# Will this change to a Trainium2 kernel pass its check?

The kernel runs 3 model parts in a row (pe, gru, lumina) on the 8 cores of one Trainium2 chip. It is written with Tile and Bass and kept as a source tree under src/, which a build step joins into one file. The check builds it, runs it in the instruction-level simulator with the race detector on, and compares the outputs with a reference. The source before the change passes.

## The change

~~~diff
--- a/src/common/norm.py
+++ b/src/common/norm.py
@@ -41,4 +41,22 @@
     k.act.after(k.dve, m)
     marks = [(line, affine(k, line, out[:, i], c[:, i], gain(i), bias(i))) for i, line in ((i, (k.dve, k.act)[i % 2]) for i in range(chunks))]
     return marks[-2:]
+def short_norm(k, x_mark, x, xb, c, sq, ln, rstd, chunks, n, width, eps, banks, out, gain, bias, idle):
+    nc, sb = k.nc, k.sb
+    wide = lambda column: column.unsqueeze(2).broadcast_to([P, chunks, n])
+    row = lambda ap: ap.unsqueeze(1).broadcast_to([P, chunks, n])
+    total = sums(k, [(xb[:, i], k.dve, x_mark - 1) for i in range(chunks)], banks[0], n)
+    idle(0)
+    k.dve.after(k.pe, total)
+    k.dve.after(k.dve, x_mark)
+    centred = k.dve.chain(nc.vector.scalar_tensor_tensor(out=c, in0=row(sb.bank(banks[0])[:, 0:n]), scalar=-1.0 / width, in1=x, op0=ALU.mult, op1=ALU.add))
+    k.act.after(k.dve, centred)
+    squared = k.act.mark(nc.scalar.activation(out=sq, in_=c, func=ACT.Square))
+    total = sums(k, [(sq[:, i], k.act, squared) for i in range(chunks)], banks[1], n)
+    idle(1)
+    m = root(k, banks[1], n, total, width, eps, ln, rstd)
+    k.dve.chain(nc.vector.tensor_mul(c, c, wide(gain)))
+    k.dve.after(k.act, m)
+    k.dve.chain(nc.vector.tensor_mul(c, c, row(rstd)))
+    return k.dve.mark(nc.vector.tensor_add(out, c, wide(bias)))
 
--- a/src/lumina/output.py
+++ b/src/lumina/output.py
@@ -30,16 +30,13 @@
     twice = sb.l_xT[:, :, :].rearrange("p c t -> p (c t)").unsqueeze(1).broadcast_to([P, 2, XC * OWN])
     x2 = sb.l_x2[:, :, :].rearrange("p (two c) t -> p two (c t)", two=2)
     k.dve.after(k.act, x_mark)
+    k.dve.mark(nc.vector.tensor_tensor(out=sb.l_x2b[:, :, :].rearrange("p (two c) t -> p two (c t)", two=2), in0=x2, in1=twice, op=ALU.add))
     x2_mark = k.dve.mark(nc.vector.tensor_tensor(out=x2, in0=x2, in1=twice, op=ALU.add))
-    k.act.after(k.dve, x2_mark)
-    copied = k.act.mark(nc.scalar.copy(sb.l_x2b[:, :, :], sb.l_x2[:, :, :]))
-    h2 = norm.feature_norm(
-        k, sb.l_x2[:, :, :], x2_mark, [(sb.l_x2b[:, i], k.act, copied) for i in range(KC)], sb.l_c[:, :, :], sb.l_sq2[:, :, :], sb.l_rstd[:, 1], sb.l_rstd[:, 0],
-        KC, OWN, WIDTH, sb.k_eps[:, 1:2], BANKS_NORM, sb.l_h2[:, :, :], lambda i: sb.l_g2[:, i : i + 1], lambda i: mod.vector(k, SHIFT_M, i),
-        lambda i: warm(k, BANK_SPARE, (4, 6)[i]),
+    h2 = norm.short_norm(
+        k, x2_mark, sb.l_x2[:, :, :], sb.l_x2b[:, :, :], sb.l_c[:, :, :], sb.l_sq2[:, :, :], sb.l_rstd[:, 1], sb.l_rstd[:, 0], KC, OWN, WIDTH,
+        sb.k_eps[:, 1:2], BANKS_NORM, sb.l_h2[:, :, :], sb.l_g2[:, :], mod.vector(k, SHIFT_M, 0, KC), lambda i: warm(k, BANK_SPARE, (3, 5)[i]),
     )
-    for line, mark in h2:
-        k.pool.after(line, mark)
+    k.pool.after(k.dve, h2)
     k.x.gather("h2", sb.l_h2all[:, :, :, :].rearrange("p r c t -> p r (c t)"), sb.l_h2[:, :, :].rearrange("p c t -> p (c t)"), (k.pool, "att"))
     warm(k, BANK_SPARE, 16)
     return x2_mark
--- a/src/schedule.py
+++ b/src/schedule.py
@@ -19,6 +19,7 @@
         g, late, early = gru.run(k, entry)
         x = enter.norm_and_send(k, g, late)
         wide, narrow = mlp.rows(k, y)
+        k.x.arrived(k.pool, "nall")
         y0.send(k, 0, 128, sb.pe_y0n[:, 0], (k.act, wide))
         y0.send(k, 128, 32, sb.pe_y0n[0:32, 1], (k.dve, narrow))
         y1.send(k, 64, 32, sb.g_y1[0:32, 1], (k.act, late))
@@ -33,6 +34,7 @@
     with passage(k, "middle", plan.MIDDLE_USE):
         x2 = lumina.middle(k, x)
         sent = k.x.sent
+        k.x.arrived(k.sp, "h2")
     y0.store(k, k.outs[0], 10, 0)
     with passage(k, "tail", plan.TAIL_USE, (y2,)):
         rows = mlp_of_lumina.run(k, x2, sent)
~~~

## Review

The diff adds short_norm to src/common/norm.py, which calls sums and root and uses k.act.after and k.dve.chain. What do sums, root and the existing feature_norm in that file wait for, and which operands do they take?

~~~text
$ cat -n src/common/norm.py | sed -n '1,45p'
1	from src.common.names import ACT, ALU, P
2	def affine(k, line, out, x, scale, shift):
3	    if line is k.act:
4	        return line.mark(k.nc.scalar.activation(out=out, in_=x, func=ACT.Identity, scale=scale, bias=shift))
5	    return line.mark(k.nc.vector.tensor_scalar(out=out, in0=x, scalar1=scale, scalar2=shift, op0=ALU.mult, op1=ALU.add))
6	def sums(k, parts, bank, n):
7	    ps = k.sb.bank(bank)[:, 0:n]
8	    for i, (part, line, mark) in enumerate(parts):
9	        k.pe.after(line, mark)
10	        inst = k.nc.tensor.matmul(ps, lhsT=k.sb.k_ones[:, :], rhs=part, start=(i == 0), stop=(i == len(parts) - 1))
11	    return k.pe.mark(inst)
12	def root(k, bank, n, mark, width, eps, ln, rstd):
13	    nc = k.nc
14	    k.act.after(k.pe, mark)
15	    m = k.act.mark(nc.scalar.activation(out=ln, in_=k.sb.bank(bank)[:, 0:n], func=ACT.Ln, scale=1.0 / width, bias=eps))
16	    k.act.after(k.act, m)
17	    m = k.act.mark(nc.scalar.activation(out=rstd, in_=ln, func=ACT.Exp, scale=-0.5))
18	    return m
19	def feature_norm(k, x, x_mark, parts, c, sq, ln, rstd, chunks, n, width, eps, banks, out, gain, bias, idle=None):
20	    nc, sb = k.nc, k.sb
21	    total = sums(k, parts, banks[0], n)
22	    mean = sb.bank(banks[0])[:, 0:n].unsqueeze(1).broadcast_to([P, chunks, n])
23	    k.dve.after(k.pe, total)
24	    k.dve.after(k.dve, x_mark)
25	    centred = k.dve.mark(nc.vector.scalar_tensor_tensor(out=c, in0=mean, scalar=-1.0 / width, in1=x, op0=ALU.mult, op1=ALU.add))
26	    if idle:
27	        idle(0)
28	    k.act.after(k.dve, centred)
29	    half = chunks // 2
30	    squares = []
31	    for a, b in ((0, half), (half, chunks)):
32	        m = k.act.mark(nc.scalar.activation(out=sq[:, a:b], in_=c[:, a:b], func=ACT.Square))
33	        squares += [(sq[:, i], k.act, m) for i in range(a, b)]
34	    total = sums(k, squares, banks[1], n)
35	    if idle:
36	        idle(1)
37	    m = root(k, banks[1], n, total, width, eps, ln, rstd)
38	    k.dve.after(k.act, m)
39	    k.dve.after(k.dve, centred)
40	    m = k.dve.chain(nc.vector.tensor_mul(c, c, rstd.unsqueeze(1).broadcast_to([P, chunks, n])))
41	    k.act.after(k.dve, m)
42	    marks = [(line, affine(k, line, out[:, i], c[:, i], gain(i), bias(i))) for i, line in ((i, (k.dve, k.act)[i % 2]) for i in range(chunks))]
43	    return marks[-2:]
~~~

Lines 1 to 43 show that sums waits for each part's mark, root waits for the matmul mark, and line 41 passes the result of chain from line 40 on as a mark. Where are chain, mark and after defined, and where does src/ define bank, vector and arrived, which the diff also calls?

~~~text
$ grep -rnE 'def (chain|mark|after|bank|vector|arrived|gather|warm|passage|send|store)\b' src
src/common/warm.py:1:def warm(k, bank, count):
src/common/arena.py:31:    def bank(self, first, count=1):
src/common/sections.py:5:def passage(k, name, uses, rows=()):
src/common/lines.py:7:    def mark(self, inst):
src/common/lines.py:11:    def chain(self, inst):
src/common/lines.py:15:    def after(self, line, value):
src/common/results.py:8:    def send(self, k, at, n, src, *ready):
src/common/results.py:14:    def arrived(self, k, line):
src/common/results.py:19:    def store(self, k, out, blocks, first):
src/common/exchange.py:6:    def send(self, key, dst, src, behind=None, **pattern):
src/common/exchange.py:14:    def gather(self, key, dst, src, behind=None):
src/common/exchange.py:18:    def arrived(self, line, key):
src/lumina/mod.py:5:def vector(k, which, c=0, count=1):
src/lumina/mod.py:31:def send(k, mark, past):
~~~

The grep placed chain at line 11, mark at line 7 and after at line 15 of src/common/lines.py. Does chain make its engine wait for the completion of the instruction at once, and what does after emit when the line waits on itself?

~~~text
$ cat -n src/common/lines.py | sed -n '1,40p'
1	class Line:
2	    def __init__(self, tc, engine, name):
3	        self.e, self.name = engine, name
4	        self.sem = tc.alloc_semaphore(f"line_{name}")
5	        self.n = 0
6	        self.seen = {}
7	    def mark(self, inst):
8	        inst.then_inc(self.sem, 1)
9	        self.n += 1
10	        return self.n
11	    def chain(self, inst):
12	        value = self.mark(inst)
13	        self.after(self, value)
14	        return value
15	    def after(self, line, value):
16	        if value and self.seen.get(line.name, 0) < value:
17	            self.e.wait_ge(line.sem, value)
18	            self.seen[line.name] = value
19	class Batch:
20	    def __init__(self, tc, name):
21	        self.name, self.sem, self.n = name, tc.alloc_semaphore(f"batch_{name}"), 0
22	    def load(self, engine, out, in_):
23	        engine.dma_start(out=out, in_=in_).then_inc(self.sem, 16)
24	        self.n += 16
25	        return self
26	    def done(self, line):
27	        if line.seen.get(self.name, 0) < self.n:
28	            line.e.wait_ge(self.sem, self.n)
29	            line.seen[self.name] = self.n
~~~

The grep placed send, gather and arrived in src/common/exchange.py at lines 6, 14 and 18. Which semaphore does arrived wait on, is the awaited value or a clear stored by key, and what does it do when called twice or on another engine?

~~~text
$ cat -n src/common/exchange.py | sed -n '1,50p'
1	class Exchange:
2	    def __init__(self, tc, nc):
3	        self.tc, self.nc = tc, nc
4	        self.left, self.sent = tc.alloc_semaphore("exchange_left"), 0
5	        self.came = {}
6	    def send(self, key, dst, src, behind=None, **pattern):
7	        if behind:
8	            self.arrived(*behind)
9	        sem = self.tc.alloc_semaphore(f"came_{key}")
10	        self.nc.gpsimd.remote_dma_broadcast_einops(dst, src, sem, self.left, **pattern)
11	        self.sent += self.nc.gpsimd.remote_dma_broadcast_local_sem_inc
12	        self.came[key] = (sem, 16)
13	        return self.sent
14	    def gather(self, key, dst, src, behind=None):
15	        return self.send(key, dst, src, behind, repeat="R p f -> S p R f")
16	    def scatter(self, key, dst, src, behind=None):
17	        return self.send(key, dst, src, behind, rearrange="R p S f -> S p R f")
18	    def arrived(self, line, key):
19	        sem, value = self.came[key]
20	        if line.seen.get(key, 0) < value:
21	            line.e.wait_ge(sem, value)
22	            line.seen[key] = value
23	    def departed(self, line, sent):
24	        if line.seen.get("left", 0) < sent:
25	            line.e.wait_ge(self.left, sent)
26	            line.seen["left"] = sent
~~~

Lines 11 to 14 of lines.py make chain wait on its own line's mark; exchange.py lines 12 and 18 to 22 make arrived a plain wait_ge of 16, seen once per line and key. Hazards: Square on Act against the gain multiply on DVE over c; Pool blocked on nall; SP blocked on h2; bytes of l_x2b. In which order does the schedule place these waits?

~~~text
$ cat -n src/schedule.py | sed -n '1,60p'
1	from concourse import mybir
2	from src.common.results import Rows
3	from src.common.sections import passage, trunk
4	from src.gru import layer as gru
5	from src.lumina import enter, plan
6	from src.lumina import layer as lumina
7	from src.lumina import mlp as mlp_of_lumina
8	from src.pe import layer as pe
9	from src.pe import mlp
10	def run(k):
11	    with k.tc.manual_schedule(engines={mybir.EngineType.SP}):
12	        stages(k)
13	def stages(k):
14	    sb = k.sb
15	    y0, y1, y2 = Rows(k, "y0", 160, 1024), Rows(k, "y1", 96, 768), Rows(k, "y2", 32, 1536)
16	    with trunk(k, "trunk"):
17	        y, entry = pe.run(k)
18	        angles = lumina.Angles(k)
19	        g, late, early = gru.run(k, entry)
20	        x = enter.norm_and_send(k, g, late)
21	        wide, narrow = mlp.rows(k, y)
22	        y0.send(k, 0, 128, sb.pe_y0n[:, 0], (k.act, wide))
23	        y0.send(k, 128, 32, sb.pe_y0n[0:32, 1], (k.dve, narrow))
24	        y1.send(k, 64, 32, sb.g_y1[0:32, 1], (k.act, late))
25	        y1.send(k, 0, 64, sb.g_y1[0:64, 0], (k.act, early()))
26	        angles.make(k)
27	    with passage(k, "heads", plan.HEADS_USE, (y0, y1)):
28	        lumina.prefetch_late(k)
29	        lumina.heads(k, angles.mark)
30	        y1.arrived(k, k.sp)
31	        y0.arrived(k, k.sp)
32	    y1.store(k, k.outs[1], 6, 0)
33	    with passage(k, "middle", plan.MIDDLE_USE):
34	        x2 = lumina.middle(k, x)
35	        sent = k.x.sent
36	    y0.store(k, k.outs[0], 10, 0)
37	    with passage(k, "tail", plan.TAIL_USE, (y2,)):
38	        rows = mlp_of_lumina.run(k, x2, sent)
39	        y2.send(k, 0, 32, sb.l_yn[:, :], *rows)
40	        k.x.departed(k.pool, k.x.sent)
41	        y2.arrived(k, k.sp)
42	    y2.store(k, k.outs[2], 2, 0)
~~~

The schedule shows SP under manual_schedule at line 11, y0.store right after the new SP wait, and y0.send and angles.make after the new Pool wait. Does passage in src/common/sections.py, named at line 3, synchronise engines by itself, or does it leave order to the kernel's marks?

~~~text
$ cat -n src/common/sections.py | sed -n '1,60p'
1	from contextlib import contextmanager
2	def trunk(k, name):
3	    return k.tc.tile_critical(name=name)
4	@contextmanager
5	def passage(k, name, uses, rows=()):
6	    fin = k.tc.alloc_semaphore(f"fin_{name}")
7	    lines = (k.pe, k.act, k.dve, k.pool, k.sp)
8	    done = {(fin, len(lines)): k.sb.whole(uses)}
9	    done |= {(r.got, 1): [r.buf[:, :, :]] for r in rows}
10	    with k.tc.tile_critical(name=name, done=done):
11	        yield
12	        for line in lines:
13	            line.after(line, line.n)
14	            line.e.nop().then_inc(fin, 1)
~~~

Sections.py lines 10 to 14 show passage as one tile_critical with a nop per engine at its end, so marks seem to carry the inner order. Where are l_c, l_x2b, l_x2, l_g2, l_sq2 and l_h2 placed and used, and who sends and awaits nall and h2?

~~~text
$ grep -rnE '\bl_(c|x2b|x2|g2|sq2|h2|rstd)\b|"(nall|h2|att)"|MIDDLE_USE|BANKS_NORM|BANK_SPARE =|short_norm|feature_norm' src
src/pe/output.py:5:BANKS_NORM = (4, 5)
src/pe/output.py:46:    return norm.feature_norm(
src/pe/output.py:48:        sb.k_eps[:, 0:1], BANKS_NORM, sb.pe_h2[:, :, :], lambda i: vectors.col(k, "pe_g_m", i), lambda i: vectors.col(k, "pe_b_m", i), idle,
src/pe/project.py:4:BANK_Q, BANK_K, BANKS_TURN, BANK_V, BANK_SPARE = 2, 3, (4, 5), 6, 7
src/pe/plan.py:10:    ("w_dn_tail", W_DN + DN_HEAD * 2048, (P, 32 - DN_HEAD, 1024), BF, "att", "down"),
src/pe/plan.py:18:    ("pe_qa", A0 + 29184, (P, 2, 1280), BF, "start", "att"),
src/pe/plan.py:19:    ("pe_ka", A0 + 34304, (P, 2, 1280), BF, "start", "att"),
src/pe/plan.py:20:    ("pe_va", A0 + 39424, (P, 10, 256), BF, "start", "att"),
src/pe/plan.py:27:    ("pe_PT0", A0, (P, 10, 512), BF, "att", "att"),
src/pe/plan.py:28:    ("pe_PT1", A0 + 10240, (P, 10, 512), BF, "att", "att"),
src/pe/plan.py:29:    ("pe_m2", A0 + 20480, (P, 2, 4, 2), F32, "att", "att"),
src/pe/plan.py:30:    ("pe_m1", A0 + 20608, (P, 2, 4), BF, "att", "att"),
src/pe/plan.py:31:    ("pe_ln", A0 + 20672, (P, 512), F32, "att", "att"),
src/pe/plan.py:32:    ("pe_rl", A0 + 22720, (P, 512), F32, "att", "att"),
src/pe/plan.py:33:    ("pe_mix", A0 + 24768, (P, 8, 160), BF, "att", "wo"),
src/pe/plan.py:34:    ("pe_xo", A0 + 44544, (P, 2, 1024), BF, "att", "att"),
src/pe/plan.py:35:    ("pe_xT", A0 + 52224, (P, 8, 160), BF, "att", "wo"),
src/gru/steps.py:5:BANKS_A, BANKS_B, BANK_SPARE = (0, 1), (2, 3), 7
src/schedule.py:33:    with passage(k, "middle", plan.MIDDLE_USE):
src/common/norm.py:19:def feature_norm(k, x, x_mark, parts, c, sq, ln, rstd, chunks, n, width, eps, banks, out, gain, bias, idle=None):
src/common/arena.py:4:STAGES = ("start", "qkv", "att", "wo", "up", "down", "gru", "gru_out", "l_in", "l_qkv", "l_att", "l_wo", "l_ff", "l_down", "end")
src/common/vectors.py:16:    ("v_rows", 1792, (P, P), BF, "start", "att"),
src/lumina/output.py:6:BANKS, BANK_SUM, BANKS_NORM, BANK_SPARE = (0, 1, 2, 6), 7, (3, 4), 5
src/lumina/output.py:22:    reduce.exchange(k, "att", spreads, "nall")
src/lumina/output.py:26:    att, mark = reduce.total(k, "att", BANK_SUM, [])
src/lumina/output.py:29:    k.dve.chain(nc.vector.tensor_mul(sb.l_x2[:, :, :], att, gate))
src/lumina/output.py:31:    x2 = sb.l_x2[:, :, :].rearrange("p (two c) t -> p two (c t)", two=2)
src/lumina/output.py:35:    copied = k.act.mark(nc.scalar.copy(sb.l_x2b[:, :, :], sb.l_x2[:, :, :]))
src/lumina/output.py:36:    h2 = norm.feature_norm(
src/lumina/output.py:37:        k, sb.l_x2[:, :, :], x2_mark, [(sb.l_x2b[:, i], k.act, copied) for i in range(KC)], sb.l_c[:, :, :], sb.l_sq2[:, :, :], sb.l_rstd[:, 1], sb.l_rstd[:, 0],
src/lumina/output.py:38:        KC, OWN, WIDTH, sb.k_eps[:, 1:2], BANKS_NORM, sb.l_h2[:, :, :], lambda i: sb.l_g2[:, i : i + 1], lambda i: mod.vector(k, SHIFT_M, i),
src/lumina/output.py:43:    k.x.gather("h2", sb.l_h2all[:, :, :, :].rearrange("p r c t -> p r (c t)"), sb.l_h2[:, :, :].rearrange("p c t -> p (c t)"), (k.pool, "att"))
src/lumina/layer.py:4:BANK_SPARE = 7
src/lumina/layer.py:9:    k.x.arrived(k.sp, "nall")
src/lumina/mlp.py:8:    k.x.arrived(k.pe, "h2")
src/lumina/mlp.py:39:    reduce.exchange(k, "ff", spreads, "h2")
src/lumina/mlp.py:45:    y = k.dve.mark(nc.vector.tensor_add(sb.l_y[:, :, :], sb.l_c2[:, :, :], sb.l_x2[:, :, :]))
src/lumina/plan.py:11:    ("l_w_mod1", 4096, (P, 12, 256), BF, "att", "wo"),
src/lumina/plan.py:20:    ("l_g2", 3712, (P, 12), F32, "start", "end"),
src/lumina/plan.py:49:    ("l_x2", V0 + 18432, (P, 12, 32), F32, "l_wo", "l_down"),
(52 lines in all)
~~~

The grep put the old call at src/lumina/output.py from line 36 on, the h2 gather at line 43, and l_g2 and l_x2 in src/lumina/plan.py lines 20 and 49; the list stopped at 40 of 52. What lies around the norm in output.py, and what waits on Act or DVE before the gain multiply?

~~~text
$ cat -n src/lumina/output.py | sed -n '1,48p'
1	from src.common import norm
2	from src.common.names import ALU, P
3	from src.common.warm import warm
4	from src.lumina import mod, reduce
5	from src.lumina.config import GATE_A, KC, OWN, SHIFT_M, TOKENS, WIDTH, XC
6	BANKS, BANK_SUM, BANKS_NORM, BANK_SPARE = (0, 1, 2, 6), 7, (3, 4), 5
7	def partials(k, mixed):
8	    nc, sb = k.nc, k.sb
9	    spreads = []
10	    for h in range(3):
11	        k.pe.after(k.dve, mixed[h])
12	    for i in range(2):
13	        k.stream.wait(k.pe, f"l_w_o{i}")
14	    for m in range(KC):
15	        ps = sb.bank(BANKS[m % 4])[:, 0:TOKENS]
16	        cols = slice(m * P, (m + 1) * P)
17	        if m >= 4:
18	            k.pe.after(*spreads[m - 4])
19	        nc.tensor.matmul(ps, lhsT=sb.l_w_o[:, 0, cols], rhs=sb.l_mix[:, 0], start=True, stop=False)
20	        mark = k.pe.mark(nc.tensor.matmul(ps, lhsT=sb.l_w_o[0:64, 1, cols], rhs=sb.l_mix[0:64, 1], start=False, stop=True))
21	        spreads.append(reduce.spread(k, m, ps, mark, 0))
22	    reduce.exchange(k, "att", spreads, "nall")
23	def finish(k, x_mark):
24	    nc, sb = k.nc, k.sb
25	    warm(k, BANK_SPARE, 20)
26	    att, mark = reduce.total(k, "att", BANK_SUM, [])
27	    gate = mod.vector(k, GATE_A, 0, KC).unsqueeze(2).broadcast_to([P, KC, OWN])
28	    k.dve.after(k.pe, mark)
29	    k.dve.chain(nc.vector.tensor_mul(sb.l_x2[:, :, :], att, gate))
30	    twice = sb.l_xT[:, :, :].rearrange("p c t -> p (c t)").unsqueeze(1).broadcast_to([P, 2, XC * OWN])
31	    x2 = sb.l_x2[:, :, :].rearrange("p (two c) t -> p two (c t)", two=2)
32	    k.dve.after(k.act, x_mark)
33	    x2_mark = k.dve.mark(nc.vector.tensor_tensor(out=x2, in0=x2, in1=twice, op=ALU.add))
34	    k.act.after(k.dve, x2_mark)
35	    copied = k.act.mark(nc.scalar.copy(sb.l_x2b[:, :, :], sb.l_x2[:, :, :]))
36	    h2 = norm.feature_norm(
37	        k, sb.l_x2[:, :, :], x2_mark, [(sb.l_x2b[:, i], k.act, copied) for i in range(KC)], sb.l_c[:, :, :], sb.l_sq2[:, :, :], sb.l_rstd[:, 1], sb.l_rstd[:, 0],
38	        KC, OWN, WIDTH, sb.k_eps[:, 1:2], BANKS_NORM, sb.l_h2[:, :, :], lambda i: sb.l_g2[:, i : i + 1], lambda i: mod.vector(k, SHIFT_M, i),
39	        lambda i: warm(k, BANK_SPARE, (4, 6)[i]),
40	    )
41	    for line, mark in h2:
42	        k.pool.after(line, mark)
43	    k.x.gather("h2", sb.l_h2all[:, :, :, :].rearrange("p r c t -> p r (c t)"), sb.l_h2[:, :, :].rearrange("p c t -> p (c t)"), (k.pool, "att"))
44	    warm(k, BANK_SPARE, 16)
45	    return x2_mark
~~~

Between centred and the new gain multiply, output.py gives only warm as idle; lines 42 and 43 put h2 behind Pool, and line 22 puts att behind nall. Lumina/plan.py is where l_x2 and l_g2 appeared: do l_c, l_sq2 and l_x2b overlap other live bytes there?

~~~text
$ cat -n src/lumina/plan.py | sed -n '1,75p'
1	from src.common.names import BF, F32, P
2	from src.pe.plan import A0
3	W0 = 68608
4	V0 = 4096
5	L0, L1 = A0, A0 + 29184 + 18048
6	ROWS = (
7	    ("l_w_qkv", W0, (P, 12, 576), BF, "down", "l_qkv"),
8	    ("l_w_o", W0 + 13824, (P, 2, 1536), BF, "down", "l_wo"),
9	    ("l_w_mod0", A0 + 29184, (P, 12, 640), BF, "wo", "wo"),
10	    ("l_w_mod3", A0 + 44544, (P, 12, 128), BF, "wo", "wo"),
11	    ("l_w_mod1", 4096, (P, 12, 256), BF, "att", "wo"),
12	    ("l_w_mod2", A0 + 20736, (P, 12, 128), BF, "wo", "wo"),
13	    ("l_w_gate", W0 + 47616, (P, 12, 512), BF, "gru", "l_ff"),
14	    ("l_w_up", W0 + 59904, (P, 12, 512), BF, "gru", "l_ff"),
15	    ("l_w_down", W0 + 72192, (P, 4, 1536), BF, "gru", "l_down"),
16	    ("l_silu", 3264, (P, 12), BF, "start", "wo"),
17	    ("l_modown", 3296, (P, 9), F32, "start", "gru"),
18	    ("l_mod", 3360, (P, 8, 9), F32, "start", "end"),
19	    ("l_g1", 3648, (P, 12), F32, "start", "end"),
20	    ("l_g2", 3712, (P, 12), F32, "start", "end"),
21	    ("l_th", 3776, (P, 12), F32, "start", "gru"),
22	    ("l_c0", 3872, (P, 12), F32, "start", "gru"),
23	    ("l_n", L0, (P, 768), BF, "l_in", "l_in"),
24	    ("l_nT", L0 + 1536, (P, 6, 32), BF, "l_in", "l_in"),
25	    ("l_nall", L0 + 7680, (P, 8, 6, 32), BF, "up", "l_in"),
26	    ("l_xT", L1, (P, 6, 32), BF, "l_in", "l_wo"),
27	    ("l_angx", W0 + 84480, (P, 8, 2, 32, 2), BF, "gru", "l_in"),
28	    ("l_angn", W0 + 86528, (P, 2, 2, 32), BF, "gru", "l_in"),
29	    ("l_cosT", W0 + 86784, (P, 256), BF, "gru", "l_qkv"),
30	    ("l_sinT", W0 + 87296, (P, 256), BF, "gru", "l_qkv"),
31	    ("l_recv", V0, (P, 8, 384), BF, "l_in", "l_down"),
32	    ("l_h2all", V0 + 6144, (P, 8, 12, 32), BF, "l_in", "l_ff"),
33	    ("l_hT", V0 + 12288, (P, 12, 256), BF, "l_in", "l_qkv"),
34	    ("l_sq", V0 + 18432, (P, 3, 256), BF, "l_qkv", "l_qkv"),
35	    ("l_rs", V0 + 19968, (P, 3, 256), F32, "l_qkv", "l_qkv"),
36	    ("l_ln", V0 + 23040, (P, 3, 256), F32, "l_qkv", "l_qkv"),
37	    ("l_qg", V0 + 26112, (P, 3, 256), BF, "l_qkv", "l_qkv"),
38	    ("l_t1", V0 + 27648, (P, 3, 256), BF, "l_qkv", "l_qkv"),
39	    ("l_t2", V0 + 29184, (P, 3, 256), BF, "l_qkv", "l_qkv"),
40	    ("l_qa", V0 + 30720, (P, 3, 256), BF, "l_in", "l_att"),
41	    ("l_ka", V0 + 32256, (P, 3, 256), BF, "l_in", "l_att"),
42	    ("l_va", V0 + 33792, (P, 2, 3, 128), BF, "l_in", "l_att"),
43	    ("l_PT", V0 + 35328, (P, 3, 2, 256), BF, "l_att", "l_att"),
44	    ("l_lnr", V0 + 38400, (P, 2, 256), F32, "l_att", "l_att"),
45	    ("l_rl", V0 + 40448, (P, 2, 256), F32, "l_att", "l_att"),
46	    ("l_m2", V0 + 42496, (P, 6), BF, "l_att", "l_att"),
47	    ("l_mix", V0 + 42528, (P, 2, 256), BF, "l_att", "l_wo"),
48	    ("l_send", V0 + 43552, (P, 8, 12, 32), BF, "l_wo", "l_down"),
49	    ("l_x2", V0 + 18432, (P, 12, 32), F32, "l_wo", "l_down"),
50	    ("l_x2b", V0 + 19968, (P, 12, 32), BF, "l_wo", "l_wo"),
51	    ("l_c", V0 + 20736, (P, 12, 32), F32, "l_wo", "l_wo"),
52	    ("l_sq2", V0 + 22272, (P, 12, 32), BF, "l_wo", "l_wo"),
53	    ("l_rstd", V0 + 23040, (P, 2, 32), F32, "l_wo", "l_wo"),
54	    ("l_h2", V0 + 23296, (P, 12, 32), BF, "l_wo", "l_wo"),
55	    ("l_hid", V0 + 24064, (P, 4, 256), BF, "l_ff", "l_down"),
56	    ("l_sg", V0 + 26112, (P, 2, 256), F32, "l_ff", "l_ff"),
57	    ("l_c2", V0 + 28160, (P, 12, 32), F32, "l_down", "l_down"),
58	    ("l_y", V0 + 29696, (P, 12, 32), BF, "l_down", "end"),
59	    ("l_yn", V0 + 30464, (32, 1536), BF, "l_down", "end"),
60	)
61	HEADS_USE = (
62	    "k_mats", "k_eps", "k_minus", "v_cols", "l_mod", "l_g1", "l_g2", "l_nall", "l_hT", "l_cosT", "l_sinT",
63	    "l_sq", "l_rs", "l_ln", "l_qg", "l_t1", "l_t2", "l_qa", "l_ka", "l_va", "l_PT", "l_lnr", "l_rl", "l_m2", "l_mix", "l_send", "l_recv", "l_w_qkv",
64	    "l_w_o", "l_w_gate", "l_w_up", "l_w_down",
65	)
66	MIDDLE_USE = ("k_mats", "k_eps", "l_mod", "l_g2", "l_recv", "l_x2", "l_xT", "l_x2b", "l_c", "l_sq2", "l_rstd", "l_h2", "l_h2all")
67	TAIL_USE = (
68	    "k_mats", "l_mod", "l_recv", "l_x2", "l_h2all", "l_w_gate", "l_w_up", "l_w_down", "l_sg", "l_hid", "l_send", "l_c2", "l_y", "l_yn",
69	)
~~~

Plan.py lines 49 to 54 separate l_x2b, l_c, l_sq2, l_rstd and l_h2 by offset, l_x2b ending at 19968 + 768 = 20736 where l_c begins. Pool on nall and SP on h2 are open. What does src/lumina enqueue on Pool or SP, and where do those engines wait?

~~~text
$ grep -rnE 'k\.(pool|sp)\b|x\.(gather|scatter|arrived|departed|send)\(|stream\.(put|load|push|issue)|def ' src/lumina
src/lumina/reduce.py:2:def spread(k, m, ps, mark, free):
src/lumina/reduce.py:6:    k.x.departed(line, free)
src/lumina/reduce.py:8:def exchange(k, key, spreads, behind):
src/lumina/reduce.py:10:        k.pool.after(line, mark)
src/lumina/reduce.py:11:    k.x.scatter(key, k.sb.l_recv[:, :, :], k.sb.l_send[:, :, :, :].rearrange("p s m t -> p s (m t)"), (k.pool, behind))
src/lumina/reduce.py:12:def total(k, key, bank, free):
src/lumina/reduce.py:14:    k.x.arrived(k.pe, key)
src/lumina/output.py:7:def partials(k, mixed):
src/lumina/output.py:23:def finish(k, x_mark):
src/lumina/output.py:42:        k.pool.after(line, mark)
src/lumina/output.py:43:    k.x.gather("h2", sb.l_h2all[:, :, :, :].rearrange("p r c t -> p r (c t)"), sb.l_h2[:, :, :].rearrange("p c t -> p (c t)"), (k.pool, "att"))
src/lumina/layer.py:5:def prefetch_early(k):
src/lumina/layer.py:7:        k.stream.push(key, out, in_, [(k.pe, k.up_done[7])])
src/lumina/layer.py:8:def prefetch_late(k):
src/lumina/layer.py:9:    k.x.arrived(k.sp, "nall")
src/lumina/layer.py:11:        k.stream.push(key, out, in_, [(k.pe, k.down_done)])
src/lumina/layer.py:13:    def __init__(self, k):
src/lumina/layer.py:15:    def make(self, k):
src/lumina/layer.py:17:def heads(k, angles):
src/lumina/layer.py:23:def middle(k, x):
src/lumina/mlp.py:5:def hidden(k):
src/lumina/mlp.py:8:    k.x.arrived(k.pe, "h2")
src/lumina/mlp.py:26:def run(k, x2_mark, sent):
src/lumina/project.py:6:def packs(sb):
src/lumina/project.py:13:def product(k, i, h):
src/lumina/project.py:24:def head_norm(k, i, raw, square, gain):
src/lumina/project.py:33:def values(k, t, h):
src/lumina/project.py:44:def run(k, h, tables, ones):
src/lumina/mod.py:5:def vector(k, which, c=0, count=1):
src/lumina/mod.py:8:def condition(k, cols):
src/lumina/mod.py:12:    k.pool.after(*cols)
src/lumina/mod.py:13:    k.pool.after(k.act, k.act.mark(nc.scalar.activation(out=sb.l_th[:, :], in_=cond, func=ACT.Tanh, scale=0.5)))
src/lumina/mod.py:14:    k.pool.chain(nc.gpsimd.tensor_mul(sb.l_c0[:, :], sb.l_th[:, :], cond))
src/lumina/mod.py:15:    k.pool.chain(nc.gpsimd.tensor_add(sb.l_c0[:, :], sb.l_c0[:, :], cond))
src/lumina/mod.py:16:    return k.pool.mark(nc.gpsimd.tensor_scalar_mul(sb.l_silu[:, :], sb.l_c0[:, :], 0.5))
src/lumina/mod.py:17:def chunk(k, j, silu):
src/lumina/mod.py:22:    k.pe.after(k.pool, silu)
src/lumina/mod.py:27:def columns(k, silu, blocks):
src/lumina/mod.py:31:def send(k, mark, past):
src/lumina/mod.py:33:        k.pool.after(line, m)
(65 lines in all)
~~~

The grep stopped at 40 of 65: layer.py line 9 already makes SP await nall, mlp.py line 8 makes PE await h2, and reduce.py line 11 puts Pool behind the key passed to exchange, which is nall at output.py line 22; the lines of enter.py were cut off. Does norm_and_send enqueue the nall send before Pool would wait on it?

~~~text
$ cat -n src/lumina/enter.py | sed -n '1,60p'
1	from src.common import consts, norm, rope
2	from src.common.lines import Batch
3	from src.common.names import ALU, P
4	from src.lumina import load, mod
5	from src.lumina.config import EPS, KC, SHIFT_A, XC
6	BANK_X, BANK_N, BANK_ANGLES = 5, 6, 7
7	def turn(k, rows, mark, bank, out, copier):
8	    ps = k.sb.bank_bf(bank)[:, 0 : XC * 32]
9	    k.pe.after(*mark)
10	    for c in range(XC):
11	        inst = k.nc.tensor.transpose(ps[:, c * 32 : (c + 1) * 32], rows[:, c * P : (c + 1) * P], k.sb.k_ident[0:32, 0:32])
12	    copier.after(k.pe, k.pe.mark(inst))
13	    copy = k.nc.scalar.copy if copier is k.act else k.nc.vector.tensor_copy
14	    return copier.mark(copy(out.rearrange("p c t -> p (c t)"), ps))
15	def norm_and_send(k, g, rows_mark):
16	    nc, sb = k.nc, k.sb
17	    y = sb.g_y1[0:32, 1]
18	    k.dve.after(k.act, rows_mark)
19	    for i in range(2):
20	        inst = nc.vector.bn_stats(sb.v_st[0:32, 0, i], y[:, 384 * i : 384 * i + 384])
21	    k.dve.chain(inst)
22	    stats = k.dve.mark(nc.vector.bn_aggr(sb.v_mv[0:32, 0], sb.v_st[0:32, 0].rearrange("p a b -> p (a b)")))
23	    rs = sb.v_rs[0:32, 0:1]
24	    k.pool.after(k.dve, stats)
25	    k.pool.chain(nc.gpsimd.tensor_scalar_add(rs, sb.v_mv[0:32, 0, 1:2], EPS))
26	    root = k.pool.mark(consts.inverse_root(k, rs, 1, 32))
27	    k.dve.after(k.pool, root)
28	    k.dve.after(k.dve, stats)
29	    n = k.dve.mark(nc.vector.tensor_scalar(out=sb.l_n[0:32, :], in0=y, scalar1=sb.v_mv[0:32, 0, 0:1], scalar2=rs, op0=ALU.subtract, op1=ALU.mult))
30	    k.pe.after(k.act, g.heads[6])
31	    k.pe.after(k.dve, g.tails[6])
32	    x = turn(k, y, (k.act, rows_mark), BANK_X, sb.l_xT[:, :, :], k.act)
33	    k.pool.after(k.dve, turn(k, sb.l_n[0:32, :], (k.dve, n), BANK_N, sb.l_nT[:, :, :], k.dve))
34	    k.x.gather("nall", sb.l_nall[:, :, :, :].rearrange("p r c t -> p r (c t)"), sb.l_nT[:, :, :].rearrange("p c t -> p (c t)"), (k.pool, "mod"))
35	    return x
36	def load_angles(k):
37	    batch = Batch(k.tc, "l_angles")
38	    k.pool.after(k.pe, k.down_done)
39	    load.angles(k, batch)
40	    return batch
41	def tables(k, batch):
42	    sb = k.sb
43	    batch.done(k.pool)
44	    angles = rope.Tables(sb.l_angx, BANK_ANGLES)
45	    angles.add(k, [(sb.l_angn[:, i], out[:, :].rearrange("p (c s b) -> p s c b", s=2, b=16)) for i, out in enumerate((sb.l_cosT, sb.l_sinT))])
46	    return angles.copied
47	def blank(k):
48	    nc, sb = k.nc, k.sb
49	    nc.vector.memset(sb.l_qa[64:128, :, :], 0.0)
50	    nc.vector.memset(sb.l_ka[64:128, :, :], 1.0)
51	    return k.dve.mark(nc.vector.memset(sb.l_va[:, :, :, :], 1.0))
52	def spread(k, gains):
53	    sb, marks = k.sb, []
54	    k.act.after(k.dve, gains)
55	    k.dve.after(k.dve, gains)
56	    for line in (k.dve, k.act):
57	        k.x.arrived(line, "nall")
58	    for c in range(KC):
59	        dst = sb.l_hT[:, c].rearrange("p (r t) -> p r t", t=32)
60	        line = (k.dve, k.act)[c % 2]
~~~

By the first grep, send and store are at lines 8 and 19 of src/common/results.py. Which engine issues y0.send and y0.store, so that the new waits on Pool and SP could hold something that nall or h2 needs?

~~~text
$ cat -n src/common/results.py | sed -n '1,40p'
1	from src.common.names import BF, CORES
2	RUN = 2048
3	class Rows:
4	    def __init__(self, k, name, rows, width):
5	        self.name, self.pieces = name, []
6	        self.buf = k.nc.dram_tensor(f"rows_{name}", [CORES, rows, width], BF)
7	        self.got = k.tc.alloc_semaphore(f"got_{name}")
8	    def send(self, k, at, n, src, *ready):
9	        key = f"{self.name}_{at}"
10	        for line, mark in ready:
11	            k.pool.after(line, mark)
12	        k.x.send(key, self.buf[:, at : at + n, :], src, repeat="R p f -> S R p f")
13	        self.pieces.append(key)
14	    def arrived(self, k, line):
15	        for key in self.pieces:
16	            k.x.arrived(line, key)
17	        line.e.clobber_nop([line.e.lower_ap(self.buf[:, :, :])])
18	        line.e.nop().then_inc(self.got, 1)
19	    def store(self, k, out, blocks, first):
20	        n = CORES * 16
21	        dst = out[first * n : (first + blocks) * n, :].rearrange("(i c b) d -> i c (b d)", c=CORES, b=16)
22	        src = self.buf[:, 16 * first : 16 * (first + blocks), :].rearrange("c (i b) d -> i c (b d)", b=16)
23	        for i in range(blocks):
24	            k.nc.sync.dma_start(out=dst[i], in_=src[i], cond=k.pid < 1, max_dma_last_dim=RUN)
~~~

Enter.py line 34 sends nall from Pool before the new Pool wait; results.py line 24 issues y0.store from SP only after the middle passage. The race on l_c stays: no printed line orders Square before the gain multiply. Does the detector report that pair of accesses?

## Verdict

1. In src/lumina/output.py the change replaces feature_norm with short_norm and writes l_x2b on DVE; in src/schedule.py it adds waits for nall on Pool and h2 on SP.
2. Old order on l_c: Act's Square reads it (norm.py 32); sums waits for those marks (line 9); root follows the matmul (line 14); DVE waits for root at line 38 before line 40 overwrites l_c.
3. New order: centred is chained, which waits only on DVE's own semaphore (lines.py 11-14). Act waits for centred, then Square reads c. DVE's next instruction multiplies c by the gain in place; k.dve.after(k.act, m) comes one line later. Root and sums put waits on Act and PE, and idle is warm. passage is one tile_critical (sections.py 10), with marks inside. DVE's write to c is therefore unordered with Square's read: a data race that could also square gained values.
4. Pool on nall: gather stands at enter.py 34, before the wait, and reduce.exchange already waits for nall (output.py 22, reduce.py 11). No cycle was seen.
5. SP on h2: the h2 gather is on Pool (output.py 43), before the SP wait; y0.store follows it. No cycle is likely.
6. l_x2b ends at V0 + 20736, where l_c begins (plan.py 50-51). The l_x2b mark directly precedes x2_mark, so x_mark - 1 names its write.
7. Readiness of mod.vector was not opened; it is likely unchanged. The race weighs most.

Forecast: data race.

## The check

~~~text
tile_stack_pe_gru_lumina.py: 44 modules, 1729 lines
E   concourse.bass_interp.WorkerRaceCondition: Worker process crashed during simulation: 1 (exit code 1), 2 (exit code 1), 3 (exit code 1), 4 (exit code 1), 5 (exit code 1), 6 (exit code 1), 7 (exit code 1), 8 (exit code 1)
E   Worker 1 raised bass_rust.RaceCondition: Single-core race (core 0)
E   WRITE(timed_kernel/l_c_216) without proper synchronization with prior op READ(timed_kernel/l_c_216) which is Activation instruction #228, but this WRITE is only synchronized with Activation instructions through #227.
E   Prior Instruction I-3923 : ACT Activation wait:S[fin_heads]>=5 out=[dt.bfloat16@timed_kernel/l_sq2_217_set:[[384, 128], [1, 384]]] in=[dt.float32@timed_kernel/l_c_216_set:[[384, 128], [1, 384]], 0, 1, 0] func=ActivationFunctionType.Square  update:S[line_act]++1 layer=timed_kernel
E   Current Instruction I-3946 : DVE TensorTensor wait:S[line_dve]>=229 out=[dt.float32@timed_kernel/l_c_216_set:[[384, 128], [1, 384]]] in=[dt.float32@timed_kernel/l_c_216_set:[[384, 128], [1, 384]], dt.float32@timed_kernel/l_g2_185_set:[[12, 128], [1, 12], [0, 32]]] op=AluOpType.mult  update:S[line_dve]++1 layer=timed_kernel
E   Prior READ AP: PhysicalAccessPattern(ap=[[384, 128], [1, 384]], offset=0, dtype=dt.float32, dynamic_ap_info=None, memref='timed_kernel/l_c_216', memsetref='timed_kernel/l_c_216_set', shape_register=None, bass_ap=None)
E   Current WRITE AP: PhysicalAccessPattern(ap=[[384, 128], [1, 384]], offset=0, dtype=dt.float32, dynamic_ap_info=None, memref='timed_kernel/l_c_216', memsetref='timed_kernel/l_c_216_set', shape_register=None, bass_ap=None)
E   Shadow view of prior READ:2283
E   Shadow view of current WRITE:2283
E   Prior Instruction Traceback:
E     File "test_sim_stack_pe_gru_lumina.py", line 1161, in test_tile_stack_pe_gru_lumina
E       _rtest()
E     File "test_sim_stack_pe_gru_lumina.py", line 867, in test_tile_stack_pe_gru_lumina
E       _ret = tile_stack_pe_gru_lumina_kernel(tc, ins, outs)
E     File "src/main.py:35, in tile_stack_pe_gru_lumina_kernel
E       schedule__run(k)
E     File "src/schedule.py:12, in schedule__run
E       schedule__stages(k)
E     File "src/schedule.py:35, in schedule__stages
E       x2 = lumina_layer__middle(k, x)
E     File "src/lumina/layer.py:24, in lumina_layer__middle
E       x2 = lumina_output__finish(k, x)
E     File "src/lumina/output.py:35, in lumina_output__finish
E       h2 = common_norm__short_norm(
E     File "src/common/norm.py:54, in common_norm__short_norm
E       squared = k.act.mark(nc.scalar.activation(out=sq, in_=c, func=common_names__ACT.Square))
E   Current Instruction Traceback:
E     File "test_sim_stack_pe_gru_lumina.py", line 1161, in test_tile_stack_pe_gru_lumina
E       _rtest()
E     File "test_sim_stack_pe_gru_lumina.py", line 867, in test_tile_stack_pe_gru_lumina
E       _ret = tile_stack_pe_gru_lumina_kernel(tc, ins, outs)
E     File "src/main.py:35, in tile_stack_pe_gru_lumina_kernel
E       schedule__run(k)
E     File "src/schedule.py:12, in schedule__run
E       schedule__stages(k)
E     File "src/schedule.py:35, in schedule__stages
E       x2 = lumina_layer__middle(k, x)
E     File "src/lumina/layer.py:24, in lumina_layer__middle
E       x2 = lumina_output__finish(k, x)
E     File "src/lumina/output.py:35, in lumina_output__finish
...
E     File "src/common/norm.py:58, in common_norm__short_norm
E       k.dve.chain(nc.vector.tensor_mul(c, c, wide(gain)))
E   caused by RuntimeError: in instruction I-3946: OpDebugInfo(OpDebugInfoData { op_name: None, tensorizer_id: None, filename: Some("tile_stack_pe_gru_lumina.py"), lineno: Some(484), bass_funcname: Some("common_norm__short_norm"), kernel_name: Some("test_tile_stack_pe_gru_lumina:timed_kernel"), 
E   (The other workers' errors are in this exception's `raised`, and on stderr.)
1 failed
~~~

## Finding the cause

The detector did report the pair: DVE's gain multiply in short_norm at norm.py line 58 writes l_c while Act's Square at line 54 reads it. The patch makes DVE wait for squared before that multiply. Does the kernel then pass, or does another hazard of the change appear?

The message names l_c: the write by DVE TensorTensor I-3946 (norm.py line 58, multiply by l_g2) is not ordered after the read by Act's Square I-3923 (line 54). It says that the write is synchronized with Activation instructions only through #227, while Square is #228. After centred, chain makes DVE wait for DVE's own mark 229, as the message shows, and Act is released by the same mark, so both may run at once. In the old feature_norm DVE waited for the mark of root at line 38 before its first overwrite of c, and root followed the matmul over the squares. The change moved the gain multiply ahead of k.dve.after(k.act, m) and gave it no wait for squared.

~~~diff
--- a/src/common/norm.py
+++ b/src/common/norm.py
@@ -55,6 +55,7 @@
     total = sums(k, [(sq[:, i], k.act, squared) for i in range(chunks)], banks[1], n)
     idle(1)
     m = root(k, banks[1], n, total, width, eps, ln, rstd)
+    k.dve.after(k.act, squared)
     k.dve.chain(nc.vector.tensor_mul(c, c, wide(gain)))
     k.dve.after(k.act, m)
     k.dve.chain(nc.vector.tensor_mul(c, c, row(rstd)))
~~~

The kernel likely passes: the gain multiply then follows Square's mark and can still overlap the second sum and root, as the change intended. The waits on Pool and SP stay, and a cycle through them is unlikely on the lines read.

~~~text
tile_stack_pe_gru_lumina.py: 44 modules, 1730 lines
Relative error of output 0 in the simulator: 2.944e-03
Relative error of output 1 in the simulator: 3.911e-03
Relative error of output 2 in the simulator: 4.379e-03
1 passed
~~~

## Why

In short_norm of src/common/norm.py, Act's Square reads l_c while DVE's next instruction multiplies l_c in place by l_g2. Both follow the mark of centred on line_dve, but DVE had no wait on line_act for Square: the wait for root's mark stood one line too late. The run of the changed kernel ended in RaceCondition, naming the write at line 58 and the read at line 54, with DVE synchronized with Act only through #227 and Square being #228. Adding k.dve.after(k.act, squared) before the multiply was the sole edit, and that run passed with the new Pool and SP waits still in place.

For l_c in this norm, a DVE wait for Square's mark or a later Act mark before the first in-place multiply held, and the version whose only such wait came after that multiply failed.

Read before the verdict: src/common/norm.py:1-45, src/common/lines.py:1-40, src/common/exchange.py:1-50, src/schedule.py:1-60, src/common/sections.py:1-60, src/lumina/output.py:1-48, src/lumina/plan.py:1-75, src/lumina/enter.py:1-60, src/common/results.py:1-40.
